# Will this change to a Trainium2 kernel pass its check?

The kernel runs 3 model parts in a row (gemma1b, dsv2, olmo1) on the 8 cores of one Trainium2 chip. It is written with Tile and Bass and kept as a source tree under src/, which a build step joins into one file. The check builds it, runs it in the instruction-level simulator with the race detector on, and compares the outputs with a reference. The source before the change passes.

## The change

~~~diff
--- a/src/olmo1/plan.py
+++ b/src/olmo1/plan.py
@@ -3,9 +3,9 @@
     row = k.sb.row
     row("B", 0, ("o_kT", [128, 96, 128], BF), ("o_w", [128, 3, 16, 256], BF))
     row("C", 0, ("o_keys", [128, 2, 32, 128], BF))
-    at = row("C", 0, ("o_v0", [128, 64, 128], BF), ("y1T", [128, 8, 2, 48], BF), ("o_c", [128, 16, 48], BF), ("o_sq", [128, 16, 48], BF),
-             ("o_mix", [128, 8, 2, 48], BF))
+    at = row("C", 0, ("o_v0", [128, 64, 128], BF), ("o_c", [128, 16, 48], BF), ("o_sq", [128, 16, 48], BF), ("o_mix", [128, 8, 2, 48], BF))
     assert at <= 22656
+    row("A", 44128, ("y1T", [128, 8, 2, 48], BF))
     row("D", 36864, ("o_v1", [128, 16, 128], BF))
     at = row("D", 46272, ("o_v2", [128, 16, 128], BF), ("o_wo", [128, 16, 256], BF))
     assert at == 58560
--- a/src/olmo1/project.py
+++ b/src/olmo1/project.py
@@ -11,7 +11,7 @@
     k.pool.wait(k.pool.last)
     k.m["ones_f"] = k.pool.done(k.nc.gpsimd.memset(sb.tiny("ones_f", [128, 1], F32)[:], 1.0))
 def send(k):
-    k.m["y1T"] = k.exchange.gather(k.sb["y1T"][:], k.sb["y1b"][:, :, 0:48], "R p m t -> S p R m t", after=[k.m["y1b", 0, 1], k.m["xg", 1]])
+    k.m["y1T"] = k.exchange.gather(k.sb["y1T"][:], k.sb["y1b"][:, :, 0:48], "R p m t -> S p R m t", after=[k.m["y1b", 0, 1]])
 def center(k, bank):
     sb, y = k.sb, k.sb["y1T"][:].rearrange("p r m t -> p (r m) t")
     mean, t = column_sums(k, bank, [y[:, j, :] for j in range(16)], sb["over2048"][:], [k.m["y1T"], k.m["over2048"]])
~~~

## Review

The change moves y1T from region C to region A at 44128 and drops the wait on k.m["xg", 1] in send of src/olmo1/project.py. Which lines of src/ name y1T, xg or y1b?

~~~text
$ grep -rnE 'y1T|"xg"|y1b' src
src/olmo1/project.py:14:    k.m["y1T"] = k.exchange.gather(k.sb["y1T"][:], k.sb["y1b"][:, :, 0:48], "R p m t -> S p R m t", after=[k.m["y1b", 0, 1], k.m["xg", 1]])
src/olmo1/project.py:16:    sb, y = k.sb, k.sb["y1T"][:].rearrange("p r m t -> p (r m) t")
src/olmo1/project.py:17:    mean, t = column_sums(k, bank, [y[:, j, :] for j in range(16)], sb["over2048"][:], [k.m["y1T"], k.m["over2048"]])
src/olmo1/project.py:18:    k.dve.wait(k.m["y1T"], t)
src/olmo1/plan.py:6:    at = row("C", 0, ("o_v0", [128, 64, 128], BF), ("y1T", [128, 8, 2, 48], BF), ("o_c", [128, 16, 48], BF), ("o_sq", [128, 16, 48], BF),
src/olmo1/out.py:11:    k.m["y2b"] = k.banks.free[bank] = tt(k.dve, y2[:], out, sb["y1b"][:, :, 0:48], ALU.add)
src/phases/last.py:43:    inputs.load_wo(k, [k.m["y1b", 0, 1], k.m["d_mix", 1].read])
src/phases/dsv2.py:29:        inputs.load_down(k, range(6), k.m["xg", 0])
src/dsv2/mlp.py:6:    k.pe.wait(k.m["d_pad"], k.m[w], k.m["xg", h], k.banks.free[bank])
src/dsv2/mlp.py:64:    e = k.banks.free[bank] = tt(k.dve, sb["y1b"][:, tile_, cols], y, sb["x2"][:, tile_, cols], ALU.add)
src/dsv2/mlp.py:66:        k.m["y1b", g, i] = e
src/dsv2/rows.py:4:    k.pe.wait([k.m["y1b", g, m] for g in ((0, 1), (2,))[tile] for m in tiles], k.banks.free[bank])
src/dsv2/rows.py:6:        t = turn(k, k.banks.turn(bank, 128, 128, 128 * (m - first)), sb["y1b"][:, m, cols], k.c["ident"], mark=True)
src/dsv2/plan.py:27:    row("D", 3584, ("y1_tok", [128, 2, 256], BF), *((f"d_hid{g}", [128, 6, n], BF) for g, (_, n) in enumerate(GROUPS)), ("y1b", [128, 2, 256], BF))
src/dsv2/out.py:35:    k.m["xg", g] = k.exchange.gather(sb[f"xg{g}"].bitcast(I32)[:], sb["xg_src"].bitcast(I32)[:, g, :], "R p c -> S p R c", after=[a, k.m["xg_src", g], *before])
src/dsv2/out.py:39:    k.dve.wait(k.m["xg", g])
~~~

y1T is written by the gather at src/olmo1/project.py:14 and read in center. Open hazards: bytes of region A from 44128 shared with a live tile, an overwrite in A without a wait, exchange order lost without xg 1, and the later offsets in C. Which lines place tiles in rows or regions?

~~~text
$ grep -rnE 'row\(|region|\.place\(|def row|def tiny' src
src/olmo1/plan.py:4:    row("B", 0, ("o_kT", [128, 96, 128], BF), ("o_w", [128, 3, 16, 256], BF))
src/olmo1/plan.py:5:    row("C", 0, ("o_keys", [128, 2, 32, 128], BF))
src/olmo1/plan.py:6:    at = row("C", 0, ("o_v0", [128, 64, 128], BF), ("y1T", [128, 8, 2, 48], BF), ("o_c", [128, 16, 48], BF), ("o_sq", [128, 16, 48], BF),
src/olmo1/plan.py:9:    row("D", 36864, ("o_v1", [128, 16, 128], BF))
src/olmo1/plan.py:10:    at = row("D", 46272, ("o_v2", [128, 16, 128], BF), ("o_wo", [128, 16, 256], BF))
src/olmo1/plan.py:12:    at = row("D", 40960, ("o_e", [96, 128], F32), ("o_p", [96, 128], BF), ("o_pT", [128, 96], BF), ("o_qk", [128, 4, 48], BF),
src/olmo1/plan.py:15:    row("D", 25600, ("o_cg", [128, 16, 48], BF))
src/olmo1/plan.py:16:    row("D", 31232, ("o_s", [128, 96], F32))
src/olmo1/out.py:12:def rows(k, bank):
src/main.py:19:    gemma_plan.place(k)
src/main.py:20:    dsv2_plan.place(k)
src/main.py:21:    olmo1_plan.place(k)
src/gemma1b/inputs.py:20:def _by_row(k, name):
src/gemma1b/inputs.py:24:    batch.load(*_by_row(k, "w_k"))
src/gemma1b/inputs.py:27:    k.m[name] = k.stream.load(*_by_row(k, name), after)
src/gemma1b/plan.py:6:    row("A", 0, ("x_tok", [128, 3, 1152], BF), ("xT", [128, 9, 384], BF), ("w_k", [128, 9, 256], BF), ("w_v", [128, 9, 256], BF),
src/gemma1b/plan.py:9:    row("B", 0, ("w_gate", [128, KT * FF + PAD], BF), ("w_up", [128, KT * FF + PAD], BF), ("w_down", [128, 7, 1152], BF))
src/gemma1b/plan.py:10:    row("B", 0, *((f"y0_side{g}", [128, KT, 128], BF) for g in (0, 1)), *((f"y0_rows{g}", [128, 1152], BF) for g in (0, 1)))
src/gemma1b/plan.py:11:    row("C", 22656, ("junk", [128, 3, 1152], BF), ("x48", [48, 1152], BF))
src/gemma1b/plan.py:12:    at = row("D", 0, ("mask", [128, 2, 384], BF), ("cos", [128, 3, 128], BF), ("sin", [128, 3, 128], BF), ("head_gains", [1, 512], BF),
src/gemma1b/plan.py:17:    at = row("D", at, ("mixT", [128, 2, 192], BF), ("cos_q", [128, 2, 128], BF), ("sin_q", [128, 2, 128], BF))
src/gemma1b/plan.py:19:    at = row("D", 32768, ("xo", [128, KT, OWN], BF), ("x1", [128, KT, OWN], F32), ("nsq", [128, KT, OWN], BF), ("yg", [128, KT, OWN], F32))
src/gemma1b/plan.py:21:        at = row("D", at, (f"h_src{g}", [128, KT, EACH], BF), (f"yr_src{g}", [128, KT + 2, EACH], BF))
src/gemma1b/plan.py:22:    at = row("D", at, ("y0_tok", [16, 1152], BF))
src/gemma1b/plan.py:25:        row("D", BLOCK * g + 4096, (f"y_src{g}", [128, 8, KT, EACH], BF), (f"y_dst{g}", [128, 8, KT, EACH], BF))
src/gemma1b/plan.py:26:    row("D", BLOCK * 2, ("hT2", [128, 8, KT, EACH], BF), ("hid2", [128, 7, 128], BF), ("gate2", [128, 7, 128], BF))
src/gemma1b/plan.py:27:    at = row("D", 43712, *((f"hT{g}", [128, 8, KT, EACH], BF) for g in (0, 1)), *((f"hid{g}", [128, 7, 128], BF) for g in (0, 1)),
src/common/arena.py:20:    def tiny(self, name, shape, dtype):
src/common/arena.py:27:    def row(self, zone, at, *items):
src/common/ops.py:27:def rowmax(k, out, a):
src/common/softmax.py:3:def row_softmax(k, name, parts, scale):
src/dsv2/rows.py:2:def rows(k, tile, bank, tiles=(0, 1)):
src/dsv2/plan.py:5:    row("C", 0, ("d_wq", [128, 9, 384], BF), ("d_wkv", [128, 9, 192], BF), ("d_lift", [128, 4, 512], BF), ("d_wo", [128, 16, 256], BF),
src/dsv2/plan.py:7:    at = row("C", 24704, ("d_wq_raw", [128, 16, 384], BF), ("d_wkv_raw", [128, 16, 192], BF))
src/dsv2/plan.py:9:    row("A", 0, ("d_gate", [128, 16 * FF + PAD], BF), ("d_up", [128, 16 * FF + PAD], BF))
src/dsv2/plan.py:10:    at = row("D", 43712, *((f"yr{h}", [128, 8, 11, 16], BF) for h in (0, 1)),
src/dsv2/plan.py:13:    at = row("D", at, ("qn", [128, 2, 256], BF), ("q_raw", [128, 256], BF), ("q_rot", [128, 256], BF), ("d_t1", [128, 128], F32),
src/dsv2/plan.py:17:    row("D", 56768, ("fold2", [128, 384], F32))
src/dsv2/plan.py:18:    row("D", 60096, ("x2", [128, 2, 256], F32))
src/dsv2/plan.py:19:    row("D", 0, ("lat_sq0", [128, 4, 128], BF), ("lat_r0", [128, 128], F32), ("d_prob0", [128, 2, 128], F32), ("d_probn0", [128, 2, 128], BF),
(49 lines in all)
~~~

The row lines showed d_gate and d_up from the start of A in src/dsv2/plan.py:9; y1T would lie at 44128. They left the size of zone A unknown, and d_gate and d_up use FF and PAD. How does src/common/arena.py place a row, how large is each zone, and is there any check of overlap?

~~~text
$ cat -n src/common/arena.py | sed -n '1,60p'
1	from concourse import mybir
2	BASE = 16512
3	ZONES = {"CONST": (0, 8192), "A": (8192, 46080), "B": (54272, 49152), "C": (103424, 47232), "D": (150656, 62176)}
4	SIZE = {mybir.dt.bfloat16: 2, mybir.dt.float32: 4}
5	class Arena:
6	    def __init__(self, nc):
7	        self.nc, self.tensors, self.tiny_at = nc, {}, ZONES["CONST"][0]
8	        self.at = {}
9	        self.used = set()
10	        nc.alloc_sbuf_tensor("arena", [128, sum(size for _, size in ZONES.values()) // 2], mybir.dt.bfloat16)
11	    def put(self, name, shape, dtype, zone, at):
12	        size = SIZE[dtype]
13	        for n in shape[1:]:
14	            size *= n
15	        start, room = ZONES[zone]
16	        assert at % 32 == 0 and at + size <= room, (name, zone, at, size, room)
17	        self.at[name] = at
18	        self.tensors[name] = self.nc.alloc_sbuf_tensor_at(name, list(shape), dtype, offset=BASE + start + at)
19	        return self.tensors[name]
20	    def tiny(self, name, shape, dtype):
21	        size = SIZE[dtype]
22	        for n in shape[1:]:
23	            size *= n
24	        at, self.tiny_at = self.tiny_at, self.tiny_at + (size + 31) // 32 * 32
25	        self.used.add(name)
26	        return self.put(name, shape, dtype, "CONST", at)
27	    def row(self, zone, at, *items):
28	        for name, shape, dtype in items:
29	            size = SIZE[dtype]
30	            for n in shape[1:]:
31	                size *= n
32	            self.put(name, shape, dtype, zone, at)
33	            at += (size + 31) // 32 * 32
34	        return at
35	    def __getitem__(self, name):
36	        self.used.add(name)
37	        return self.tensors[name]
~~~

src/common/arena.py:15-16 asserts that the offset is a multiple of 32 and that a tile fits its zone: A has 46080 bytes, and y1T ends at 44128 + 8*2*48*2 = 45664. Tile overlap is not checked there. What values do FF and PAD have, which fix the ends of d_gate and d_up?

~~~text
$ grep -rnE '\b(FF|PAD|GROUPS|KT|OWN|EACH|BLOCK)\b.* = |\b(PAD|FF)\b' src
src/gemma1b/config.py:1:TOKENS, D, HEAD, FF = 384, 1152, 256, 864
src/gemma1b/config.py:2:KT = 9
src/gemma1b/config.py:3:OWN = 48
src/gemma1b/config.py:7:HIDDEN = [(128 * j, min(128, FF - 128 * j)) for j in range(7)]
src/gemma1b/config.py:8:PAD = 128 * 7 - FF
src/gemma1b/config.py:9:PARTS = ((0, 512), (512, FF))
src/gemma1b/config.py:10:GROUPS, EACH = 3, 16
src/gemma1b/inputs.py:5:from src.gemma1b.config import FF, GROUPS, HIDDEN, KT, PAD, PARTS, WINDOW
src/gemma1b/inputs.py:40:    out = k.sb[name][:, FF * k0 : FF * k1].rearrange("p (k c) -> p k c", c=FF)[:, :, c0:c1]
src/gemma1b/inputs.py:50:        k.m["pad"] = k.pool.done(k.nc.gpsimd.memset(k.sb[name][:, KT * FF : KT * FF + PAD], 0.0))
src/gemma1b/mlp.py:3:from src.gemma1b.config import EACH, FF, HIDDEN, KT
src/gemma1b/mlp.py:9:            t = mm(k, k.banks.acc(bank, 128, 128), sb[w][:, FF * kt + h0 : FF * kt + h0 + 128], sb[f"hT{g}"][:, :, kt, :],
src/gemma1b/mlp.py:22:            t = mm(k, k.banks.acc(bank, 128, 128), sb[w][:, FF * kt + h0 : FF * kt + h0 + 128], sb[f"hT{g}"][:, :, kt, :],
src/gemma1b/plan.py:2:from src.gemma1b.config import EACH, FF, GROUPS, KT, OWN, PAD
src/gemma1b/plan.py:3:BLOCK = 8704
src/gemma1b/plan.py:9:    row("B", 0, ("w_gate", [128, KT * FF + PAD], BF), ("w_up", [128, KT * FF + PAD], BF), ("w_down", [128, 7, 1152], BF))
src/dsv2/config.py:1:TOKENS, D, FF = 256, 2048, 684
src/dsv2/config.py:5:HIDDEN = [(128 * j, min(128, FF - 128 * j)) for j in range(6)]
src/dsv2/config.py:6:PAD = 128 * 6 - FF
src/dsv2/config.py:7:GROUPS = ((0, 48), (48, 80), (128, 128))
src/dsv2/inputs.py:5:from src.dsv2.config import FF, HIDDEN, PAD
src/dsv2/inputs.py:20:    out = k.sb[f"d_{name}"][:, FF * k0 : FF * k1].rearrange("p (k c) -> p k c", c=FF)
src/dsv2/inputs.py:25:        k.m["d_pad"] = k.pool.done(k.nc.gpsimd.memset(k.sb[name][:, 16 * FF : 16 * FF + PAD], 0.0))
src/dsv2/mlp.py:3:from src.dsv2.config import FF, GROUPS, HIDDEN, half
src/dsv2/mlp.py:8:        t = mm(k, k.banks.acc(bank, 128, n), k.sb[w][:, FF * kt + h0 : FF * kt + h0 + 128], k.sb[f"xg{h}"][:, kt // 2, 128 * (kt % 2) + c0 : 128 * (kt % 2) + c0 + n],
src/dsv2/plan.py:2:from src.dsv2.config import FF, GROUPS, PAD
src/dsv2/plan.py:9:    row("A", 0, ("d_gate", [128, 16 * FF + PAD], BF), ("d_up", [128, 16 * FF + PAD], BF))
~~~

The search for xg and y1b pointed to src/phases/last.py, which loads wo after y1b. In which order does that phase call send, the dsv2 mlp and the olmo1 stages?

~~~text
$ cat -n src/phases/last.py | sed -n '1,70p'
1	from src.common import act_tables
2	from src.common.warm import warm
3	from src.dsv2 import mlp, out, rows
4	from src.gemma1b import finish
5	from src.olmo1 import attend, inputs, project
6	from src.olmo1 import out as o_out
7	from src.phases.keys import turn_keys
8	from src.phases.mlp import UP
9	def dsv2_mlp_and_olmo1(k):
10	    up = lambda g, j: mlp.up_tile(k, g, j, UP[j % 2])
11	    def down(g, *quads, banks=(0, 1, 2, 3)):
12	        for n in quads:
13	            mlp.down(k, g, n // 2, n % 2, banks[n], n % 2 == 1)
14	    act_tables.use(k, "silu")
15	    out.start_scales(k, 0)
16	    warm(k, 5, 5)
17	    out.end_scales(k, 0, 5)
18	    for j in range(6):
19	        up(0, j)
20	    mlp.silu(k, 0)
21	    mlp.product(k, 0)
22	    up(1, 0)
23	    down(0, 0, 1, 2, 3, banks=(5, 6, 7, 5))
24	    out.w_o(k, 1, 4)
25	    out.residual(k, 1, 4)
26	    project.prepare(k)
27	    out.send(k, 1, 4)
28	    k.m["kT free"] = [k.m["up done", 2], k.m["rows", "y0_0"], k.m["rows", "y0_1"]]
29	    inputs.load_keys(k, 0, k.m["query", 1, 1])
30	    for i in range(3):
31	        inputs.load_projection(k, i, k.m["down 1", 2])
32	    inputs.load_keys(k, 1, [k.m["kn", 1, 1], k.m["d_v", 1], k.m["d_out", 1]])
33	    up(1, 1)
34	    turn_keys(k, (4, 5), 0, 1)
35	    up(1, 2), up(1, 3)
36	    turn_keys(k, (4, 5), 2, 3)
37	    inputs.load_keys(k, 2, k.m["keys read", 0])
38	    up(1, 4), up(1, 5)
39	    mlp.silu(k, 1)
40	    finish.turn_rows(k, 2, (4, 5))
41	    mlp.finish(k, 0, 6)
42	    project.send(k)
43	    inputs.load_wo(k, [k.m["y1b", 0, 1], k.m["d_mix", 1].read])
44	    inputs.load_values(k, 2, k.m["y0 read"])
45	    inputs.load_values(k, 3, ())
46	    mlp.product(k, 1)
47	    out.start_scales(k, 1)
48	    down(1, 0, 1, 2, 3)
49	    finish.send_rows(k)
50	    out.end_scales(k, 1, 5)
51	    act_tables.use(k, "exp")
52	    up(2, 0)
53	    up(2, 1)
54	    turn_keys(k, (6, 7), 4, 5)
55	    project.center(k, 4)
56	    for i in range(3):
57	        project.project(k, i, 5)
58	    project.token_scales(k, 4)
59	    turn_keys(k, (6, 7), 6, 7)
60	    inputs.load_values(k, 1, k.m["keys read", 1])
61	    up(2, 2)
62	    project.rotate(k, 4, 5)
63	    mlp.finish(k, 1, 4)
64	    turn_keys(k, (6, 7), 8, 9, 10, 11)
65	    inputs.load_values(k, 0, k.m["keys read", 2])
66	    rows.rows(k, 0, 5)
67	    for name in ("y0_0", "y0_1", "y0_2", "y1_0"):
68	        k.finished.output(k.sp, name)
69	    attend.scores(k, 0, 96, 4)
70	    up(2, 3)
~~~

The search for y1T, xg and y1b showed exchange.gather called for y1T and xg. Where is the exchange class defined, and which lines of src/ gather, scatter or make an exchange?

~~~text
$ grep -rnE 'exchange|class |def gather' src
src/olmo1/project.py:14:    k.m["y1T"] = k.exchange.gather(k.sb["y1T"][:], k.sb["y1b"][:, :, 0:48], "R p m t -> S p R m t", after=[k.m["y1b", 0, 1], k.m["xg", 1]])
src/olmo1/attend.py:58:        k.m["o_mix"] = k.exchange.gather(sb["o_mix"][:].rearrange("p r h b -> p r (h b)"), sb["o_q"][:], "R p f -> S p R f", after=[a])
src/olmo1/out.py:19:    k.m["rows", "y2"] = k.exchange.gather(k.rows["y2"][:, :, :], tok[:], "R p c -> S p R c", after=[a])
src/gemma1b/mlp.py:56:        k.m["y", g] = k.exchange.scatter(sb[f"y_dst{g}"][:], sb[f"y_src{g}"][:], "R p S k t -> S p R k t", after=[k.m["y part", g, i] for i in range(3)])
src/gemma1b/finish.py:27:    k.m["yr", g] = k.exchange.gather(sb[f"yr{g}"].bitcast(I32)[:].rearrange("p r a b -> p r (a b)"), src.bitcast(I32)[:].rearrange("p a b -> p (a b)"),
src/gemma1b/finish.py:57:    k.m["rows", "y0_2"] = k.exchange.gather(k.rows["y0_2"][:, :, :], k.y0_own[:, :], after=[k.m["y0 read"]])
src/gemma1b/out.py:23:    k.m["w parts", a] = k.exchange.scatter(flat("w_dst"), flat("w_src"), "R p S f -> S p R f", after=parts)
src/gemma1b/out.py:80:    k.m["hT", g] = k.exchange.gather(k.sb[f"hT{g}"][:], k.sb[f"h_src{g}"][:], "R p k t -> S p R k t", after=[k.m["h", g], *after])
src/phases/last.py:86:    k.pool.wait(k.exchange.all_read)
src/phases/attention.py:24:    k.exchange.prime()
src/schedule.py:11:    k.pool.wait(k.exchange.all_read)
src/common/finished.py:1:class Finished:
src/common/kit.py:4:from src.common.exchange import Exchange
src/common/kit.py:14:class Kit:
src/common/kit.py:26:        self.exchange = Exchange(self)
src/common/arena.py:5:class Arena:
src/common/banks.py:2:class Banks:
src/common/stream.py:4:class Stream:
src/common/lanes.py:1:class Mark:
src/common/lanes.py:4:class Lane:
src/common/consts.py:24:class Batch:
src/common/exchange.py:4:class Exchange:
src/common/exchange.py:25:    def gather(self, out, in_, word=None, after=()):
src/dsv2/mlp.py:52:        k.m["d_y", g, i] = k.exchange.scatter(dst[:, :, i, :], src[:, :, i, :], "R p S t -> S p R t", after=[k.m["d_y part", g, i, b] for b in (0, 1)])
src/dsv2/mlp.py:55:        k.m["d_y", g, 0] = k.m["d_y", g, 1] = k.exchange.scatter(dst[:], src[:], "R p S i t -> S p R i t", after=parts)
src/dsv2/project.py:19:    k.m["kvT", g] = k.exchange.gather(sb[f"kvT{g}"][:].rearrange("p (r t) -> p r t", r=8), sb[f"kv_src{g}"][:], "R p t -> S p R t", after=[e])
src/dsv2/rows.py:10:    k.m["rows", name] = k.exchange.gather(k.rows[name][:, :, :], sb["y1_tok"][:, tile, at], "R p c -> S p R c", after=[e])
src/dsv2/attend.py:32:        k.m["d_mix", g] = k.exchange.gather(sb[f"d_mix{g}"][:], sb["d_mix_src"][:], "R p h t -> S p R h t", after=[e, k.m["y0b", 2] if g else None])
src/dsv2/out.py:35:    k.m["xg", g] = k.exchange.gather(sb[f"xg{g}"].bitcast(I32)[:], sb["xg_src"].bitcast(I32)[:, g, :], "R p c -> S p R c", after=[a, k.m["xg_src", g], *before])
src/build.py:43:class Module:
src/build.py:112:            self.edit(n.lineno, line.index(n.name.encode(), line.index(b"class " if isinstance(n, ast.ClassDef) else b"def ", n.col_offset) + 4), n.name, self.prefix + n.name)
~~~

d_up starts at 22080 in A and its bytes end at 22080 + (16*684 + 84)*2 = 44136, so y1T from 44128 covers its last 8 bytes, which are pad columns. Still open: the exchange order without xg 1 and the later offsets in C. Does up_tile in src/dsv2/mlp.py read those columns, and after which waits?

~~~text
$ cat -n src/dsv2/mlp.py | sed -n '1,70p'
1	from src.common.kit import ACT, ALU
2	from src.common.ops import act_copy, activate, copy, mm, tt
3	from src.dsv2.config import FF, GROUPS, HIDDEN, half
4	def _product(k, g, j, w, bank):
5	    (_, n), (h, c0), h0 = GROUPS[g], half(g), HIDDEN[j][0]
6	    k.pe.wait(k.m["d_pad"], k.m[w], k.m["xg", h], k.banks.free[bank])
7	    for kt in range(16):
8	        t = mm(k, k.banks.acc(bank, 128, n), k.sb[w][:, FF * kt + h0 : FF * kt + h0 + 128], k.sb[f"xg{h}"][:, kt // 2, 128 * (kt % 2) + c0 : 128 * (kt % 2) + c0 + n],
9	               kt == 0, kt == 15, mark=kt == 15)
10	    return t
11	def zero_rows(k):
12	    for g in range(3):
13	        for rows in (slice(32, 64), slice(64, 128)):
14	            k.pool.wait(k.pool.last)
15	            k.m["d_zeros"] = k.pool.done(k.nc.gpsimd.memset(k.sb[f"d_hid{g}"][rows, 5, :], 0.0))
16	def _a(k, g):
17	    c0 = half(g)[1]
18	    return k.sb["d_a"][:, :, c0 : c0 + GROUPS[g][1]]
19	def up_tile(k, g, j, banks):
20	    sb, (c0, n), size = k.sb, GROUPS[g], HIDDEN[j][1]
21	    for w, bank, out in (("d_gate", banks[0], _a(k, g)), ("d_up", banks[1], sb[f"d_hid{g}"])):
22	        t = _product(k, g, j, w, bank)
23	        k.dve.wait(t, k.m["r2", half(g)[0]], k.m["d_hid", 1] if g == 2 else None, k.m["d_zeros"])
24	        k.m["d_ab", g] = k.banks.free[bank] = tt(k.dve, out[0:size, j, 0:n], k.banks.acc(bank, size, n), sb["r2"][0:size, c0 : c0 + n], ALU.mult)
25	def _parts(j0, j1):
26	    return [(slice(0, 128), slice(j0, min(j1, 5)))] * (j0 < 5) + [(slice(0, HIDDEN[-1][1]), slice(5, 6))] * (j1 == 6)
27	def silu(k, g, j0=0, j1=6):
28	    k.act.wait(k.m["d_ab", g])
29	    for rows, tiles in _parts(j0, j1):
30	        a = _a(k, g)[rows, tiles, :]
31	        k.m["d_silu", g] = activate(k, a, a, ACT.Silu)
32	def product(k, g, j0=0, j1=6):
33	    k.dve.wait(k.m["d_silu", g])
34	    for rows, tiles in _parts(j0, j1):
35	        hid = k.sb[f"d_hid{g}"][rows, tiles, :]
36	        k.m["d_hid", g] = tt(k.dve, hid, _a(k, g)[rows, tiles, :], hid, ALU.mult)
37	def down(k, g, i, quad, bank, on_act):
38	    sb, n, src = k.sb, GROUPS[g][1], k.sb[f"d_y_src{g}"]
39	    y = k.banks.acc(bank, 128, 4 * n).rearrange("p (s t) -> p s t", s=4)
40	    k.pe.wait(k.m["d_down"], k.m["d_hid", g], k.banks.free[bank])
41	    for s in range(4):
42	        m = 2 * (4 * quad + s) + i
43	        for j in range(6):
44	            t = mm(k, y[:, s, :], sb["d_down"][:, j, 128 * m : 128 * m + 128], sb[f"d_hid{g}"][:, j, :], j == 0, j == 5, mark=j == 5)
45	    lane = k.act if on_act else k.dve
46	    lane.wait(t)
47	    out = src[:, 4 * quad : 4 * quad + 4, i, :]
48	    e = k.banks.free[bank] = act_copy(k, out, y) if on_act else copy(k.dve, out, y)
49	    k.m["d_y part", g, i, quad] = e
50	    dst = sb[f"d_y_dst{g}"]
51	    if quad and g == 2:
52	        k.m["d_y", g, i] = k.exchange.scatter(dst[:, :, i, :], src[:, :, i, :], "R p S t -> S p R t", after=[k.m["d_y part", g, i, b] for b in (0, 1)])
53	    elif quad and i:
54	        parts = [k.m["d_y part", g, a, b] for a in (0, 1) for b in (0, 1)]
55	        k.m["d_y", g, 0] = k.m["d_y", g, 1] = k.exchange.scatter(dst[:], src[:], "R p S i t -> S p R i t", after=parts)
56	def finish(k, g, bank, tiles=(0, 1)):
57	    sb, (c0, n), count = k.sb, GROUPS[g], len(tiles)
58	    y, tile_ = k.banks.acc(bank, 128, count * n), slice(tiles[0], tiles[-1] + 1)
59	    k.pe.wait([k.m["d_y", g, i] for i in tiles], k.banks.free[bank])
60	    for r in range(8):
61	        t = mm(k, y, k.c["ident"], sb[f"d_y_dst{g}"][:, r, tile_, :], r == 0, r == 7, mark=r == 7)
62	    k.dve.wait(t)
63	    cols, y = slice(c0, c0 + n), y.rearrange("p (i t) -> p i t", i=count)
64	    e = k.banks.free[bank] = tt(k.dve, sb["y1b"][:, tile_, cols], y, sb["x2"][:, tile_, cols], ALU.add)
65	    for i in tiles:
66	        k.m["y1b", g, i] = e
~~~

The grep gave Exchange in src/common/exchange.py, with gather at line 25. Which semaphores does gather count, and what does dropping one member of after change?

~~~text
$ cat -n src/common/exchange.py | sed -n '1,60p'
1	from concourse import mybir
2	from src.common.lanes import Mark
3	F32 = mybir.dt.float32
4	class Exchange:
5	    def __init__(self, k):
6	        self.k, self.sends = k, 0
7	        self.all_read = []
8	    def _send(self, after, out, in_, **word):
9	        pool = self.k.pool
10	        pool.wait(after)
11	        n, self.sends = self.sends, self.sends + 1
12	        arrived, read = self.k.tc.alloc_semaphore(f"arrived{n}"), self.k.tc.alloc_semaphore(f"read{n}")
13	        trigger = pool.eng.remote_dma_broadcast_einops(out, in_, remote_sem=arrived, local_sem=read, **word)
14	        mark = Mark(arrived, trigger.ins.remote_sem_inc())
15	        mark.read = Mark(read, pool.eng.remote_dma_broadcast_local_sem_inc)
16	        mark.ready = after
17	        self.all_read.append(mark.read)
18	        return mark
19	    def prime(self):
20	        sb = self.k.sb
21	        if "prime_src" not in sb.tensors:
22	            self.k.m["prime_src"] = self.k.pool.done(self.k.nc.gpsimd.memset(sb.tiny("prime_src", [128, 2], F32)[:], 0.0))
23	        landing = sb.tiny(f"prime{self.sends}", [128, 8, 2], F32)
24	        self.all_read.append(self.gather(landing[:], sb["prime_src"][:], "R p c -> S p R c", after=[self.k.m["prime_src"]]))
25	    def gather(self, out, in_, word=None, after=()):
26	        return self._send(after, out, in_, repeat=word or "R p f -> S R p f")
27	    def scatter(self, out, in_, word, after=()):
28	        return self._send(after, out, in_, rearrange=word)
~~~

src/phases/last.py:42 calls project.send before up(2, 0) to up(2, 3) at lines 52, 53, 61 and 70. What do the remaining lines of that file call, above all up(2, 5)?

~~~text
$ cat -n src/phases/last.py | sed -n '66,110p'
66	    rows.rows(k, 0, 5)
67	    for name in ("y0_0", "y0_1", "y0_2", "y1_0"):
68	        k.finished.output(k.sp, name)
69	    attend.scores(k, 0, 96, 4)
70	    up(2, 3)
71	    attend.turn_scores(k, 4, 5, 6)
72	    attend.softmax(k, 5, 6)
73	    up(2, 4)
74	    up(2, 5)
75	    attend.turn_probs(k, 5, 6)
76	    act_tables.use(k, "silu")
77	    mlp.silu(k, 2)
78	    mlp.product(k, 2)
79	    attend.mix(k, 0, 96, 4)
80	    down(2, 0, 1, 2, 3)
81	    o_out.w_o(k, 4)
82	    o_out.rows(k, 5)
83	    mlp.finish(k, 2, 6, (0,))
84	    rows.rows(k, 1, 5, (0,))
85	    warm(k, 8, 4)
86	    k.pool.wait(k.exchange.all_read)
87	    mlp.finish(k, 2, 7, (1,))
88	    rows.rows(k, 1, 4, (1,))
~~~

xg is gathered at src/dsv2/out.py:35 and its mark is waited on at line 39. What does that gather depend on, and which lanes wait for its mark?

~~~text
$ cat -n src/dsv2/out.py | sed -n '1,60p'
1	import concourse.bass as bass
2	from src.common.kit import ALU, F32, I32, X
3	from src.common.norms import over_tokens, squares
4	from src.common.ops import copy, mm, ts, tt
5	from src.dsv2.config import EPS, YT
6	def _cols(g):
7	    return slice(128 * g, 128 * g + 128)
8	def w_o(k, g, bank):
9	    sb = k.sb
10	    k.pe.wait(k.m["d_mix", g], k.m["loaded", "d_wo"], k.banks.free[bank])
11	    for m in (0, 1):
12	        for j in range(16):
13	            k.m["d_out", g] = mm(k, k.banks.acc(bank, 128, 128, 128 * m), sb["d_wo"][:, j, 128 * m : 128 * m + 128],
14	                                 sb[f"d_mix{g}"][:, j // 2, j % 2, :], j == 0, j == 15, mark=j == 15)
15	def residual(k, g, bank):
16	    sb, dve = k.sb, k.dve
17	    shape = lambda a: a.rearrange("p (r o t) -> p r o t", r=8, o=1)
18	    dve.wait(k.m["d_out", g], k.m["gains"])
19	    for m in (0, 1):
20	        x = sb[f"yr{g}"][:, :, bass.ds((k.dve_pid * 2 + m) % YT, 1), :]
21	        a = tt(dve, shape(sb["x2"][:, m, _cols(g)]), shape(k.banks.acc(bank, 128, 128, 128 * m)), x, ALU.add)
22	    k.banks.free[bank] = k.m["x2", g] = a
23	    dve.wait(a)
24	    e = tt(dve, sb["xg_src"][:, g, 0:256].rearrange("p (m t) -> p m t", m=2), sb["x2"][:, :, _cols(g)], over_tokens(k.g["d_m"], 128), ALU.mult)
25	    k.m["xg_src", g] = e
26	    k.m["x2_sq", g] = squares(k, sb["x2"][:, :, _cols(g)], a, sb["x2_sq"][:, :, _cols(g)])
27	def send(k, g, bank):
28	    sb = k.sb
29	    k.pe.wait(k.m["x2_sq", g], k.m["ones"], k.banks.free[bank])
30	    for m in (0, 1):
31	        t = mm(k, k.banks.acc(bank, 128, 1), sb["x2_sq"][:, m, _cols(g)], sb["ones"][:, 0:1], m == 0, m == 1, mark=m == 1)
32	    k.dve.wait(t)
33	    a = k.banks.free[bank] = copy(k.dve, sb["xg_src"].bitcast(F32)[:, g, 128:129], k.banks.acc(bank, 128, 1))
34	    before = [k.m["y0b", 2]] if g else []
35	    k.m["xg", g] = k.exchange.gather(sb[f"xg{g}"].bitcast(I32)[:], sb["xg_src"].bitcast(I32)[:, g, :], "R p c -> S p R c", after=[a, k.m["xg_src", g], *before])
36	def start_scales(k, g):
37	    sb = k.sb
38	    total, scale = sb.tiny(f"x2_total{g}", [128, 1], F32), sb.tiny(f"x2_scale{g}", [128, 1], F32)
39	    k.dve.wait(k.m["xg", g])
40	    parts = sb[f"xg{g}"].bitcast(F32)[:, :, 128:129].rearrange("p r c -> p c r")
41	    a = k.dve.done(k.nc.vector.tensor_reduce(out=total[:], in_=parts, axis=X, op=ALU.add))
42	    k.dve.wait(a)
43	    a = ts(k.dve, total[:], total[:], 1.0 / 2048, ALU.mult, EPS, ALU.add)
44	    k.pool.wait(a, k.pool.last)
45	    k.m["x2_scale", g] = tt(k.pool, scale[:], total[:], sb["minus_half"][:], ALU.pow)
46	def end_scales(k, g, bank):
47	    sb, scale = k.sb, k.sb[f"x2_scale{g}"]
48	    k.pe.wait(k.m["x2_scale", g], k.m["ident_f"], k.banks.free[bank])
49	    t = mm(k, k.banks.acc(bank, 128, 128), scale[:].to_broadcast([128, 128]), sb["ident_f"][:], True, True, mark=True)
50	    k.dve.wait(t)
51	    k.m["r2", g] = k.banks.free[bank] = copy(k.dve, sb["r2"][:, _cols(g)], k.banks.acc(bank, 128, 128))
~~~

The lines showed that src/dsv2/mlp.py:8 reads 128 columns from 684*15 + 640 = 10900, so up to 11028, and (11028 - 11024) columns lie in y1T; up(2, 5) at src/phases/last.py:74 runs after send. column_sums is called by center with the y1T mark, and its text was not shown by any lines so far. Does src/common/norms.py make the PE lane wait for y1T, which would order up(2, 5) after the arrival?

~~~text
$ cat -n src/common/norms.py | sed -n '1,40p'
1	from src.common.kit import ACT, ALU
2	from src.common.ops import activate, mm, rsqrt, ts, tt
3	def over_tokens(gain, tokens):
4	    return gain.unsqueeze(2).to_broadcast([gain.shape[0], gain.shape[1], tokens])
5	def over_tiles(row, tiles):
6	    return row.unsqueeze(1).to_broadcast([row.shape[0], tiles, row.shape[1]])
7	def column_sums(k, bank, pieces, ones, ready, first=0):
8	    n = pieces[0].shape[-1]
9	    out = k.banks.acc(bank, 128, n, first)
10	    k.pe.wait(ready, k.banks.free[bank])
11	    for i, piece in enumerate(pieces):
12	        one = ones[i] if isinstance(ones, (list, tuple)) else ones
13	        t = mm(k, out, one, piece, i == 0, i == len(pieces) - 1, mark=i == len(pieces) - 1)
14	    return out, t
15	def squares(k, src, ready, sq):
16	    k.act.wait(ready)
17	    return activate(k, sq, src, ACT.Square)
18	def token_scale(k, sq, ready, scale, dim, bank, ones=None):
19	    pieces = [sq[:, i, :] for i in range(sq.shape[1])]
20	    sums, t = column_sums(k, bank, pieces, ones or k.sb["ones"][:], [ready, k.m["ones"]])
21	    k.act.wait(t, k.m["eps"])
22	    c = k.banks.free[bank] = rsqrt(k, scale, scale, sums, 1.0 / dim, k.sb["eps"][:])
23	    return c
24	def pooled_start(k, sq, ready, total, dim, bank):
25	    n = sq.shape[-1]
26	    out = k.banks.acc(bank, n, 1)
27	    k.pe.wait(ready, k.m["ones"], k.banks.free[bank])
28	    for i in range(sq.shape[1]):
29	        t = mm(k, out, sq[:, i, :], k.sb["ones"][:, 0:1], i == 0, i == sq.shape[1] - 1, mark=i == sq.shape[1] - 1)
30	    k.dve.wait(t)
31	    a = k.banks.free[bank] = ts(k.dve, total, out, 1.0 / dim, ALU.mult, 1e-6, ALU.add)
32	    k.pool.wait(a, k.m["eps"])
33	    return tt(k.pool, total, total, k.sb["minus_half"][0:n, :], ALU.pow)
34	def pooled_end(k, total, ready, bank):
35	    n = total.shape[0]
36	    out = k.banks.acc(bank, 128, n)
37	    k.pe.wait(ready, k.m["ident_f"], k.banks.free[bank])
38	    return out, mm(k, out, total.to_broadcast([n, 128]), k.sb["ident_f"][0:n, 0:n], True, True, mark=True)
~~~

Norms lines 10-13 make PE wait for the y1T mark, so up(2, 5) at src/phases/last.py:74 follows the arrival, while up(1, 5) at line 38 has no such wait. The pool waits around send decide the race with up(1, 5). Which lines of src call pool.wait, set lanes or hold a barrier?

~~~text
$ grep -rnE 'pool\.wait|all_core|barrier|Lane\(|manual_schedule' src
src/olmo1/project.py:11:    k.pool.wait(k.pool.last)
src/gemma1b/finish.py:40:    k.pool.wait(k.m["yr", g], k.m["up done", 2], k.pool.last)
src/gemma1b/qkv.py:52:    pool.wait(a, k.m.get(("kr free", slot)))
src/phases/last.py:86:    k.pool.wait(k.exchange.all_read)
src/schedule.py:11:    k.pool.wait(k.exchange.all_read)
src/common/kit.py:18:        self.pe = Lane(tc, nc.tensor, "pe")
src/common/kit.py:19:        self.act = Lane(tc, nc.scalar, "act")
src/common/kit.py:20:        self.dve = Lane(tc, nc.vector, "dve")
src/common/kit.py:21:        self.pool = Lane(tc, nc.gpsimd, "pool")
src/common/kit.py:22:        self.sp = Lane(tc, nc.sync, "sp")
src/common/exchange.py:10:        pool.wait(after)
src/common/norms.py:32:    k.pool.wait(a, k.m["eps"])
src/dsv2/inputs.py:23:    k.pool.wait(after)
src/dsv2/inputs.py:28:        k.pool.wait(k.pool.last)
src/dsv2/mlp.py:14:            k.pool.wait(k.pool.last)
src/dsv2/fold.py:29:    k.pool.wait(k.m["dsv2_small"])
src/dsv2/out.py:44:    k.pool.wait(a, k.pool.last)
~~~

The pool.wait list showed no barrier between up(1, 5) on one core and send on another. C is closed: o_c and o_mix cover d_wo, whose reader w_o(1) precedes finish(0) on PE. Still open, and put to the run: does the race or the later read of y1T bytes stop it?

## Verdict

1. The change puts y1T at A 44128 to 45664 (8*2*48*2 bytes) and drops xg 1 from send.
2. d_gate takes (16*684+84)*2 = 22056 bytes, rounded to 22080; d_up ends at 22080+22056 = 44136. y1T covers its last 8 bytes, four pad columns. arena.py:16 checks the multiple of 32 and the zone's room, not overlap.
3. For j = 5, kt = 15, mlp.py:8 reads d_up columns 10900 to 11028, those four included, in every group.
4. up(1, 5), last.py:38: a core's own send follows it, because finish(0) comes later on PE. Another core's send waits for y1b group 0, hence for this core's d_y group 0 scatter, which waits for down(0), ahead of up(1, 1). Nothing carries this core's up(1, 5) to that sender, so the remote write and this read are unordered. xg 1, sent at line 27, would not order it either.
5. up(2, 5), line 74, follows center, whose PE wait includes y1T (norms.py:10): an ordered read of foreign bytes. The results land in rows 124 to 127, which mlp.py:24 leaves out (size 44), so values likely survive.
6. Region C: o_c and o_mix cover d_wo; w_o(1) precedes finish(0) on PE, so y1b closes both. Before the next send, start_scales(1) at last.py:47 makes DVE wait for xg 1 and the pool wait for that DVE work (out.py:39 and 44).
7. The race in step 4 weighs most and likely fires at the arrival; whether step 5 is reported instead stays open.

Forecast: data race.

## The check

~~~text
tile_stack_gemma1b_dsv2_olmo1.py: 47 modules, 1876 lines
E   concourse.bass_interp.WorkerRaceCondition: Worker process crashed during simulation: 2 (exit code 1), 3 (exit code 1), 4 (exit code 1), 5 (exit code 1), 6 (exit code 1), 7 (exit code 1), 8 (exit code 1)
E   Worker 2 raised bass_rust.RaceCondition: Multi-core race on timed_kernel/y1T_225: prior op issued by core 1, current op issued by core 0 (detected on core 1)
E   WRITE(timed_kernel/y1T_225) without proper synchronization with prior op READ(timed_kernel/d_up_166) which is core 1 PE instruction #1681, but this WRITE is only synchronized with core 1 PE instructions through #1455.
E   Prior Instruction I-3179 :  PE Matmult out=[dt.float32@bank3_set:[[512, 128], [1, 80]]] in=[dt.bfloat16@timed_kernel/xg0_202_set+1982:[[2064, 128], [1, 80]], dt.bfloat16@timed_kernel/d_up_166_set+10900:[[11028, 128], [1, 128]]] start_tensor_calc=False stop_tensor_calc=True tile_size=(128, 128) tile_position=(0, 0)  update:S[lane_pe]++1 layer=timed_kernel
E   Current Instruction I-3214 :  PL RemoteDMABroadcastHostgenTriggerAnt wait:S[lane_dve]>=241 out=[dt.bfloat16@timed_kernel/y1T_225_set:[[768, 128], [1, 768]]] in=[dt.bfloat16@timed_kernel/y1b_211_set:[[512, 128], [256, 2], [1, 48]]] contiguous_bytes=96 remote_sem=172 remote_sem_name=arrived18 local_sem_update=SyncUpdate(sync_type='semaphore', id=173, ant_name='read18', update_mode='sem-add-imm', update_value=16, update_reg=None) src_stride_d=0 src_stride_i=262144 src_stride_j=512 dst_stride_s=192 dst_stride_i=262144 dst_stride_j=96 dim_i=128 dim_j=2 dst_shared=False cce=0 cce_dtype=0 replica_group_size=8 port_peer_only=False  layer=timed_kernel
E   Prior READ AP: PhysicalAccessPattern(ap=[[11028, 128], [1, 128]], offset=10900, dtype=dt.bfloat16, dynamic_ap_info=None, memref='timed_kernel/d_up_166', memsetref='timed_kernel/d_up_166_set', shape_register=None, bass_ap=None)
E   Current WRITE AP: PhysicalAccessPattern(ap=[[768, 128], [48, 2], [1, 48]], offset=0, dtype=dt.bfloat16, dynamic_ap_info=None, memref='timed_kernel/y1T_225', memsetref='timed_kernel/y1T_225_set', shape_register=None, bass_ap=None)
E   Shadow view of prior READ:1624
E   Shadow view of current WRITE:1980
E   Prior Instruction Traceback:
E     File "test_sim_stack_gemma1b_dsv2_olmo1.py", line 1161, in test_tile_stack_gemma1b_dsv2_olmo1
E       _rtest()
E     File "test_sim_stack_gemma1b_dsv2_olmo1.py", line 867, in test_tile_stack_gemma1b_dsv2_olmo1
E       _ret = tile_stack_gemma1b_dsv2_olmo1_kernel(tc, ins, outs)
E     File "src/main.py:29, in tile_stack_gemma1b_dsv2_olmo1_kernel
E       schedule__run(k)
E     File "src/schedule.py:7, in schedule__run
E       phases_last__dsv2_mlp_and_olmo1(k)
E     File "src/phases/last.py:38, in phases_last__dsv2_mlp_and_olmo1
E       up(1, 4), up(1, 5)
E     File "src/phases/last.py:10, in <lambda>
E       up = lambda g, j: dsv2_mlp__up_tile(k, g, j, phases_mlp__UP[j % 2])
E     File "src/dsv2/mlp.py:22, in dsv2_mlp__up_tile
E       t = dsv2_mlp___product(k, g, j, w, bank)
E     File "src/dsv2/mlp.py:8, in dsv2_mlp___product
E       t = common_ops__mm(k, k.banks.acc(bank, 128, n), k.sb[w][:, dsv2_config__FF * kt + h0 : dsv2_config__FF * kt + h0 + 128], k.sb[f"xg{h}"][:, kt // 2, 128 * (kt % 2) + c0 : 128 * (kt % 2) + c0 + n],
E     File "src/common/ops.py:3, in common_ops__mm
E       inst = k.nc.tensor.matmul(out, lhsT=lhsT, rhs=rhs, start=start, stop=stop)
E   Current Instruction Traceback:
E     File "test_sim_stack_gemma1b_dsv2_olmo1.py", line 1161, in test_tile_stack_gemma1b_dsv2_olmo1
E       _rtest()
E     File "test_sim_stack_gemma1b_dsv2_olmo1.py", line 867, in test_tile_stack_gemma1b_dsv2_olmo1
E       _ret = tile_stack_gemma1b_dsv2_olmo1_kernel(tc, ins, outs)
E     File "src/main.py:29, in tile_stack_gemma1b_dsv2_olmo1_kernel
E       schedule__run(k)
E     File "src/schedule.py:7, in schedule__run
E       phases_last__dsv2_mlp_and_olmo1(k)
E     File "src/phases/last.py:42, in phases_last__dsv2_mlp_and_olmo1
E       olmo1_project__send(k)
E     File "src/olmo1/project.py:14, in olmo1_project__send
...
E       trigger = pool.eng.remote_dma_broadcast_einops(out, in_, remote_sem=arrived, local_sem=read, **word)
E     File "concourse/bass.py", line 830, in remote_dma_broadcast_einops
E   (The other workers' errors are in this exception's `raised`, and on stderr.)
1 failed
~~~

## Finding the cause

The output names the data race: the WRITE of y1T by core 0 against the READ of d_up by core 1 in up(1, 5); the foreign read did not stop the run first. A from 44136 on holds no other tile: gemma tiles end at 39168, d_up at 44136. Does the check pass with y1T at 44160, the next multiple of 32?

The RaceCondition names the remote WRITE of y1T sent by core 0 from src/olmo1/project.py:14 and the READ of d_up on core 1 at src/dsv2/mlp.py:8, from up(1, 5) at src/phases/last.py:38. That read takes columns 10900 to 11028, to byte 22080 + 2*11028 = 44136 of A, while the changed line in src/olmo1/plan.py puts y1T at 44128, so eight bytes are shared. The sender waits for y1b group 0, which covers core 1 through its d_y group 0 scatter, after down(0); up(1, 5) comes later on core 1's PE, and nothing carries it to core 0. The removed xg 1 wait would not cover it, since that gather goes out before up(1, 1). The offset set it off: it ignores the last columns of the pad.

~~~diff
--- a/src/olmo1/plan.py
+++ b/src/olmo1/plan.py
@@ -5,7 +5,7 @@
     row("C", 0, ("o_keys", [128, 2, 32, 128], BF))
     at = row("C", 0, ("o_v0", [128, 64, 128], BF), ("o_c", [128, 16, 48], BF), ("o_sq", [128, 16, 48], BF), ("o_mix", [128, 8, 2, 48], BF))
     assert at <= 22656
-    row("A", 44128, ("y1T", [128, 8, 2, 48], BF))
+    row("A", 44160, ("y1T", [128, 8, 2, 48], BF))
     row("D", 36864, ("o_v1", [128, 16, 128], BF))
     at = row("D", 46272, ("o_v2", [128, 16, 128], BF), ("o_wo", [128, 16, 256], BF))
     assert at == 58560
~~~

The check likely passes. y1T lies at 44160 to 45696, past the end of d_up at 44136 and within the 46080 bytes of A, so neither up(1, 5) nor up(2, 5) shares a byte with it. The send keeps the shorter wait, and o_c and o_mix stay ordered after w_o(1).

~~~text
tile_stack_gemma1b_dsv2_olmo1.py: 47 modules, 1876 lines
Relative error of output 0 in the simulator: 5.175e-03
Relative error of output 1 in the simulator: 6.810e-03
Relative error of output 2 in the simulator: 7.752e-03
1 passed
~~~

## Why

In src/olmo1/plan.py the change put y1T at byte 44128 of A, while d_up from src/dsv2/plan.py ends at 44136. On core 1, up(1, 5) reads those eight shared bytes at src/dsv2/mlp.py:8; core 0's gather in src/olmo1/project.py writes them. The sender's wait on y1b reaches core 1's down(0), which precedes up(1, 5) on PE. The run reported a RaceCondition on this pair. Moving y1T to 44160, with xg 1 still dropped, passed; no run kept 44128 with the xg 1 wait restored.

In these runs the y1T gather failed where it landed on bytes of d_up that another core read after the last of its PE steps covered by the sender's wait, and held where y1T shared no byte with d_up.

Read before the verdict: src/common/arena.py:1-60, src/phases/last.py:1-70, src/dsv2/mlp.py:1-70, src/common/exchange.py:1-60, src/phases/last.py:66-110, src/dsv2/out.py:1-60, src/common/norms.py:1-40.
